# Will this change to a Trainium2 kernel pass its check?

The kernel runs 3 model parts in a row (bertl, olmo1, exaone) on the 8 cores of one Trainium2 chip. It is written with Tile and Bass and kept as a source tree under src/, which a build step joins into one file. The check builds it, runs it in the instruction-level simulator with the race detector on, and compares the outputs with a reference. The source before the change passes.

## The change

~~~diff
--- a/src/bertl/attend.py
+++ b/src/bertl/attend.py
@@ -26,7 +26,7 @@
     def score(u):
         b, i = divmod(u, 3)
         soft.room(u)
-        if u > 3:
+        if u == 4:
             fill(k, bank[1 + u % 2 * 2], 1)
         for h in range(2):
             e = slice(h * 64, h * 64 + 64)
@@ -69,8 +69,8 @@
         score(3)
         score(4)
         made.up(values(k, 1, bank[6]))
+        score(5)
         soft.turn(3)
-        score(5)
         nc.tensor.wait_ge(out_ve.sem, ve["v1"])
         nc.tensor.wait_ge(soft.recip.sem, 3)
         mix(0)
--- a/src/exaone/ffn.py
+++ b/src/exaone/ffn.py
@@ -1,25 +1,23 @@
 from src.common.base import ACT, ALU, P
 from src.common.order import after, end
 from src.exaone.config import B
-def project(k, weights, bank):
-    for j in range(4):
-        for kt in range(16):
-            ins = k.nc.tensor.matmul(bank[:, j * B : (j + 1) * B], weights(kt)[:, j * P : (j + 1) * P], k.t["e_x1h"][:, kt * B : (kt + 1) * B], start=kt == 0, stop=kt == 15)
-    return ins
-def gate(k):
-    nc, t, pe, ac, bank = k.nc, k.t, k.pe[3], k.ac[3], k.bank[4]
-    with k.section("e_gate") as ends:
-        pe.up(project(k, lambda kt: t["e_wg"][:, kt, :], bank))
-        after(nc.scalar, pe)
-        ac.up(nc.scalar.activation(t["e_sg"][:].rearrange("p j i -> p (j i)"), bank[:, 0:64], ACT.Silu))
-        end(ends, pe, t["e_wg"], t["e_x1h"])
-        end(ends, ac, t["e_sg"], bank)
-def up(k):
-    nc, t, pe, ve, bank = k.nc, k.t, k.pe[3], k.ve[3], k.bank[5]
-    with k.section("e_up") as ends:
-        pe.up(project(k, lambda kt: t[f"e_wu{kt // 4}"][:, kt % 4, :], bank))
+def run(k):
+    nc, t = k.nc, k.t
+    pe, ve, ac = k.pe[3], k.ve[3], k.ac[3]
+    banks = {"g": k.bank[4], "u": k.bank[5]}
+    with k.section("e_ffn") as ends:
+        for n, bank in banks.items():
+            for j in range(4):
+                for kt in range(16):
+                    w = t["e_wg"][:, kt, :] if n == "g" else t[f"e_wu{kt // 4}"][:, kt % 4, :]
+                    ins = nc.tensor.matmul(bank[:, j * B : (j + 1) * B], w[:, j * P : (j + 1) * P], t["e_x1h"][:, kt * B : (kt + 1) * B], start=kt == 0, stop=kt == 15)
+            pe.up(ins)
+        nc.scalar.wait_ge(pe.sem, 1)
+        ac.up(nc.scalar.activation(t["e_sg"][:].rearrange("p j i -> p (j i)"), banks["g"][:, 0:64], ACT.Silu))
         after(nc.vector, pe)
-        ve.up(nc.vector.tensor_tensor(t["e_hid"][:, :, 0:B], bank[:, 0:64].rearrange("p (j i) -> p j i", i=B), t["e_sg"][:], ALU.mult))
-        end(ends, pe, *(t[f"e_wu{i}"] for i in range(4)), t["e_x1h"])
-        end(ends, ve, t["e_sg"], t["e_hid"], bank)
+        after(nc.vector, ac)
+        ve.up(nc.vector.tensor_tensor(t["e_hid"][:, :, 0:B], banks["u"][:, 0:64].rearrange("p (j i) -> p j i", i=B), t["e_sg"][:], ALU.mult))
+        end(ends, pe, t["e_wg"], *(t[f"e_wu{i}"] for i in range(4)), t["e_x1h"])
+        end(ends, ac, banks["g"])
+        end(ends, ve, t["e_sg"], t["e_hid"], banks["u"])
 
--- a/src/exaone/out.py
+++ b/src/exaone/out.py
@@ -1,7 +1,7 @@
 from src.common.base import ACT, ALU, BF, P
 from src.common.order import after, end
 from src.exaone.config import B, EPS, SUM, quad
-def partial(k, name, tiles, moving, to):
+def partial(k, name, tiles, moving):
     nc, t = k.nc, k.t
     pe, ve, ac = k.pe[3], k.ve[3], k.ac[3]
     bank = k.bank[5]
@@ -13,8 +13,8 @@
         for engine, copy, by, quarters in ((nc.vector, nc.vector.tensor_copy, ve, (0, 1)), (nc.scalar, nc.scalar.copy, ac, (2, 3))):
             after(engine, pe)
             for q in quarters:
-                by.up(copy(t[to][0:B, q, :], bank[32 * q : 32 * q + B, :]))
-            end(ends, by, t[to], bank)
+                by.up(copy(t["e_part"][:, q, :], bank[32 * q : 32 * q + B, :]))
+            end(ends, by, t["e_part"], bank)
         end(ends, pe, *(t[w] for w in tiles), t[moving])
 def total(k, name, parts):
     nc, t = k.nc, k.t
--- a/src/exaone/plan.py
+++ b/src/exaone/plan.py
@@ -9,7 +9,7 @@
     rows += [(f"e_wo{i}", (192 + 4 * i) * KB, (P, 2048), BF, "o_ffnA", "e_out") for i in range(2)]
     rows += [("e_wg", 135 * KB, (P, 16, 512), BF, "e_qkv", "e_ffn"), *((f"e_wu{i}", (151 + 4 * i if i < 3 else 19) * KB, (P, 4, 512), BF, "e_attend" if i < 3 else "e_out", "e_ffn") for i in range(4))]
     rows += [(f"e_wd{i}", (3 + 4 * i) * KB, (P, 2048), BF, "e_flip", "e_close") for i in range(4)]
-    rows += [("e_xr", 167 * KB, (P, 4, 512), BF, "o_closeA", "e_qkv"), ("e_parts0", 171 * KB, (P, 4, 512), BF, "o_closeA", "e_norm"), ("e_parts1", 167 * KB, (P, 4, 512), BF, "e_attend", "e_close")]
+    rows += [("e_xr", 167 * KB, (P, 4, 512), BF, "o_closeA", "e_qkv"), ("e_parts0", 171 * KB, (P, 4, 512), BF, "o_closeA", "e_norm"), ("e_parts1", 167 * KB, (P, 4, 512), BF, "e_ffn", "e_close")]
     rows += [("e_x1", 175 * KB, (P, 512), F32, "e_qkv", "e_close"), ("e_y", 179 * KB, (P, 512), F32, "e_out", "e_close"), ("e_part", 196 * KB, (16, 4, 512), BF, "e_rows", "e_close")]
     rows += [(f"e_g{n}", (182 + i) * KB, (P, 512), BF, "o_closeA", "e_close") for i, n in enumerate("am")]
     rows += [("e_qb", 200 * KB, (P, 16, 32), BF, "o_ffnA", "e_attend"), ("e_xT", 201 * KB, (P, 17, 16), BF, "o_ffnA", "e_qkv")]
--- a/src/schedule.py
+++ b/src/schedule.py
@@ -44,7 +44,7 @@
         b_out.spread(k, ("g_a", "b_a"))
         b_out.residual(k)
         e_loads.past(k, "k", 0, 2, gate=(k.pe[0], 1))
-        bridge(k, 5, 9)
+        bridge(k, 5, 8)
         b_out.add(k, "A")
         b_out.norm(k, "A", A)
         b_out.add(k, "B")
@@ -56,7 +56,7 @@
         gather(m, 4, t["b_xgB0"][:], t["b_x1tB0"][:])
     b_out.spread(k, ("g_m", "b_m"))
     o_fold.run(k, "q")
-    bridge(k, 3, 3)
+    bridge(k, 3, 4)
     o_loads.projections(k, "kv", gate=(k.pe[1], 1))
     e_loads.past(k, "k", 2, 3)
     o_loads.output(k)
@@ -111,7 +111,7 @@
             send_later(k, m, 5 + i, y0[n], t[f"b_y0{n}"][:])
         o_attend.second(k)
         e_keys.run(k, 4, 8, by_act=True)
-        bridge(k, 3, 3)
+        bridge(k, 3, 4)
         o_loads.hidden(k, "u", range(8), gate=(k.pe[1], 1))
         o_loads.down(k, 2, 8)
         o_ffn.gates_begin(k)
@@ -154,9 +154,6 @@
 def send_rows(k, m, i, part):
     rows, to = o_close.rows_of((part,)), k.t[f"o_allB{part}"]
     to_first(k, m, i, to[:], lambda r: [(to[rows, r, :], to[rows, 0, :])])
-def send_parts(k, m, i, parts):
-    rows = [parts[16 * r : 16 * r + 16, :, :].rearrange("p q c -> p (q c)") for r in range(8)]
-    to_first(k, m, i, parts[:], lambda r: [(rows[r], rows[0])])
 def send_later(k, m, i, to, own):
     k.nc.sync.dma_start(out=to[0, :, :], in_=own)
     to_first(k, m, i, to[:, :, :], lambda r: [(to[r, :, :], own)])
@@ -188,7 +185,6 @@
         e_qkv.enter(k)
         e_qkv.run(k)
         send_later(k, m, 5, y1, t["o_y1A"][:])
-        k.nc.gpsimd.memset(t["e_parts1"][:], 0.0)
         e_loads.up(k, 0, 3)
         o_ffn.gate_up(k, "B", 8, 9)
         e_attend.turn(k)
@@ -197,7 +193,7 @@
         e_attend.flip(k)
         o_ffn.gate_up(k, "B", 11, 12)
         e_attend.mix(k)
-        e_out.partial(k, "a", ["e_wo0", "e_wo1"], "e_mT", "e_part")
+        e_out.partial(k, "a", ["e_wo0", "e_wo1"], "e_mT")
         gather_rows(m, 4, t["e_parts0"][:], t["e_part"][:])
     e_loads.up(k, 3, 4, gate=(k.pe[2], 1))
     e_loads.down(k, 0, 4)
@@ -212,18 +208,17 @@
         e_out.add_norm(k, "a", True)
         o_ffn.down(k, "B", 1, 0, 1)
         e_out.flip(k)
-        e_ffn.gate(k)
         o_ffn.down(k, "B", 1, 1, 2)
         scatter(m, 1, recv[1:2], send[1:2])
-        e_ffn.up(k)
+        e_ffn.run(k)
         o_ffn.down(k, "B", 2, 0, 1)
-        e_out.partial(k, "m", [f"e_wd{i}" for i in range(4)], "e_hid", "e_parts1")
+        e_out.partial(k, "m", [f"e_wd{i}" for i in range(4)], "e_hid")
+        gather_rows(m, 3, t["e_parts1"][:], t["e_part"][:])
         o_close.run(k, "B", (0,))
+        send_rows(k, m, 4, 0)
+        store_rows(k, None, 0)
         o_ffn.down(k, "B", 2, 1, 2)
         scatter(m, 2, recv[2:3], send[2:3], own=7)
-        send_parts(k, m, 3, t["e_parts1"])
-        send_rows(k, m, 4, 0)
-        store_rows(k, None, 0)
         o_close.run(k, "B", (1,))
         send_rows(k, m, 5, 1)
         store_rows(k, None, 1)
@@ -233,6 +228,6 @@
         send_rows(k, m, 6, 2)
         settle(k, m, 7, send[2:3])
         for q in range(4):
-            k.stores.put(k.outs[2][:, q * 512 : q * 512 + 512], t["e_xb"][32 * q : 32 * q + 16, :], by_act=True)
+            k.stores.put(k.outs[2][:, q * 512 : q * 512 + 512], t["e_xb"][32 * q : 32 * q + 16, :], by_act=q < 2)
         store_rows(k, None, 2)
 
~~~

## Review

The change touches bertl attend order, the bridge counts, the e_ffn section, e_part and e_parts1. What do the lines of the schedule around the bridge counts say about order?

~~~text
$ cat -n src/schedule.py | sed -n '1,80p'
1	from src.bertl import attend as b_attend, close as b_close, ffn as b_ffn, flip as b_flip, loads as b_loads, out as b_out
2	from src.bertl import plan as b_plan
3	from src.bertl.config import A, B, GROUPS, pieces
4	from src.common import consts
5	from src.common.base import BF
6	from src.common.exchange import gather, gather_rows, meeting, scatter, settle
7	from src.common.first import Stores, to_first
8	from src.common.warm import bridge
9	from src.exaone import attend as e_attend, ffn as e_ffn, keys as e_keys, loads as e_loads, out as e_out
10	from src.exaone import plan as e_plan, qkv as e_qkv
11	from src.olmo1 import attend as o_attend, close as o_close, enter as o_enter, ffn as o_ffn, fold as o_fold, loads as o_loads, out as o_out
12	from src.olmo1 import plan as o_plan, qkv as o_qkv, tables as o_tables
13	from src.olmo1.config import PARTS
14	LIFE = ["start", "b_flip", "b_qkv", "b_attend", "b_out", "b_up", "b_down", "b_close", "o_enter", "o_qkv", "o_attend", "o_out", "e_keys"]
15	LIFE += ["o_ffnA", "o_closeA", "e_qkv", "e_attend", "e_flip", "e_mix", "e_out", "e_rows", "e_norm", "e_ffn", "e_close", "o_upB", "o_downB", "o_closeB", "end"]
16	def place(k, arena):
17	    for table in (consts.table("start", "end"), b_plan.table(), o_plan.table(), e_plan.table()):
18	        arena.place(table, LIFE)
19	def run(k):
20	    bertl(k)
21	    group_b(k, olmo1(k))
22	def bertl(k):
23	    t = k.t
24	    out, got = ({n: [t[f"b_{x}{p}"] for p in pieces(n)] for n in "AB"} for x in "sg")
25	    b_loads.first(k)
26	    k.stores = Stores(k)
27	    consts.make(k.nc, t)
28	    with meeting(k, [*got["A"], *got["B"], *(t[f"b_xg{c}"] for c in ("A0", "A1", "B0"))], sems=5) as m:
29	        b_loads.vectors(k)
30	        o_loads.first(k)
31	        e_loads.first(k)
32	        e_qkv.tables(k)
33	        b_loads.hidden(k, gate=(k.pe[2], 3))
34	        b_loads.own(k)
35	        o_loads.projections(k, "q")
36	        bridge(k, 7, 14)
37	        b_flip.run(k)
38	        b_attend.run(k)
39	        b_out.project(k, "A")
40	        scatter(m, 0, got["A"], out["A"])
41	        b_out.project(k, "B")
42	        scatter(m, 1, got["B"], out["B"])
43	        o_tables.columns(k)
44	        b_out.spread(k, ("g_a", "b_a"))
45	        b_out.residual(k)
46	        e_loads.past(k, "k", 0, 2, gate=(k.pe[0], 1))
47	        bridge(k, 5, 9)
48	        b_out.add(k, "A")
49	        b_out.norm(k, "A", A)
50	        b_out.add(k, "B")
51	        b_out.flip(k, "A", A)
52	        for i in range(2):
53	            gather(m, 2 + i, t[f"b_xgA{i}"][:], t[f"b_x1tA{i}"][:])
54	        b_out.norm(k, "B", B)
55	        b_out.flip(k, "B", B)
56	        gather(m, 4, t["b_xgB0"][:], t["b_x1tB0"][:])
57	    b_out.spread(k, ("g_m", "b_m"))
58	    o_fold.run(k, "q")
59	    bridge(k, 3, 3)
60	    o_loads.projections(k, "kv", gate=(k.pe[1], 1))
61	    e_loads.past(k, "k", 2, 3)
62	    o_loads.output(k)
63	    with meeting(k, [*got["A"], t["o_ng0"], t["o_ng1"]], sems=4) as m:
64	        b_ffn.up(k, "A", 0)
65	        b_ffn.up(k, "A", 1)
66	        o_fold.run(k, "k")
67	        for i in range(2):
68	            b_ffn.down(k, "A", 4 * i, 4 * i + 4)
69	            scatter(m, i, got["A"][2 * i : 2 * i + 2], out["A"][2 * i : 2 * i + 2])
70	        b_ffn.up(k, "B", 0)
71	        e_loads.past(k, "k", 3, 4, gate=(k.pe[3], 1))
72	        o_loads.hidden(k, "g", (0, 1))
73	        b_close.add(k, "A")
74	        b_ffn.down(k, "B", 0, 1)
75	        b_close.norm(k, "A")
76	        b_ffn.down(k, "B", 1, 3)
77	        o_enter.norm(k)
78	        b_ffn.down(k, "B", 3, 4)
79	        o_enter.flip(k)
80	        for i in range(2):
~~~

What does the old order of gate, up, partial, send_parts, send_rows and the stores look like in the last part of the schedule?

~~~text
$ cat -n src/schedule.py | sed -n '160,239p'
160	def send_later(k, m, i, to, own):
161	    k.nc.sync.dma_start(out=to[0, :, :], in_=own)
162	    to_first(k, m, i, to[:, :, :], lambda r: [(to[r, :, :], own)])
163	def store_rows(k, y1, part=None):
164	    for q in range(4) if part is None else PARTS[part]:
165	        dst = k.outs[1][:, q * 512 : q * 512 + 512].rearrange("(n r i) c -> n r i c", n=2, i=32)
166	        if part is None:
167	            k.stores.put(dst[0], y1[:, 32 * q : 32 * q + 32, :])
168	        else:
169	            k.stores.put(dst[1].rearrange("r i c -> i r c"), k.t[f"o_allB{part}"][32 * q : 32 * q + 32, :, :])
170	def group_b(k, y0):
171	    t = k.t
172	    send, recv = shares_of(k, "A")
173	    y1 = k.nc.dram_tensor("y1A", [8, 128, 512], BF)
174	    store_y0(k, y0)
175	    with meeting(k, [*recv, t["e_xr"], t["e_parts0"], y1]) as m:
176	        e_loads.queries(k, gate=(k.pe[2], 8))
177	        for i in range(3):
178	            o_ffn.down(k, "A", i)
179	            scatter(m, i, recv[i : i + 1], send[i : i + 1])
180	        o_ffn.gate_up(k, "B", 0, 4)
181	        o_close.run(k, "A", (0, 1, 2))
182	        gather_rows(m, 3, t["e_xr"][:], t["o_y1A"][:])
183	        e_loads.past(k, "v", 0, 4, gate=(k.pe[3], 1))
184	        e_loads.output(k)
185	        e_loads.gains(k)
186	        e_loads.columns(k, "e_wg", "exaone_w_gate")
187	        o_ffn.gate_up(k, "B", 4, 8)
188	        e_qkv.enter(k)
189	        e_qkv.run(k)
190	        send_later(k, m, 5, y1, t["o_y1A"][:])
191	        k.nc.gpsimd.memset(t["e_parts1"][:], 0.0)
192	        e_loads.up(k, 0, 3)
193	        o_ffn.gate_up(k, "B", 8, 9)
194	        e_attend.turn(k)
195	        e_attend.scores(k)
196	        o_ffn.gate_up(k, "B", 9, 11)
197	        e_attend.flip(k)
198	        o_ffn.gate_up(k, "B", 11, 12)
199	        e_attend.mix(k)
200	        e_out.partial(k, "a", ["e_wo0", "e_wo1"], "e_mT", "e_part")
201	        gather_rows(m, 4, t["e_parts0"][:], t["e_part"][:])
202	    e_loads.up(k, 3, 4, gate=(k.pe[2], 1))
203	    e_loads.down(k, 0, 4)
204	    store_rows(k, y1)
205	    o_ffn.gate_up(k, "B", 12, 16)
206	    send, recv = shares_of(k, "B")
207	    with meeting(k, [*recv, t["e_parts1"], *(t[f"o_allB{i}"] for i in range(3))], sems=8) as m:
208	        o_ffn.down(k, "B", 0, 0, 2)
209	        e_out.total(k, "a", "e_parts0")
210	        o_ffn.down(k, "B", 0, 2, 4)
211	        scatter(m, 0, recv[0:1], send[0:1])
212	        e_out.add_norm(k, "a", True)
213	        o_ffn.down(k, "B", 1, 0, 1)
214	        e_out.flip(k)
215	        e_ffn.gate(k)
216	        o_ffn.down(k, "B", 1, 1, 2)
217	        scatter(m, 1, recv[1:2], send[1:2])
218	        e_ffn.up(k)
219	        o_ffn.down(k, "B", 2, 0, 1)
220	        e_out.partial(k, "m", [f"e_wd{i}" for i in range(4)], "e_hid", "e_parts1")
221	        o_close.run(k, "B", (0,))
222	        o_ffn.down(k, "B", 2, 1, 2)
223	        scatter(m, 2, recv[2:3], send[2:3], own=7)
224	        send_parts(k, m, 3, t["e_parts1"])
225	        send_rows(k, m, 4, 0)
226	        store_rows(k, None, 0)
227	        o_close.run(k, "B", (1,))
228	        send_rows(k, m, 5, 1)
229	        store_rows(k, None, 1)
230	        e_out.total(k, "m", "e_parts1")
231	        e_out.add_norm(k, "m", False)
232	        o_close.run(k, "B", (2,))
233	        send_rows(k, m, 6, 2)
234	        settle(k, m, 7, send[2:3])
235	        for q in range(4):
236	            k.stores.put(k.outs[2][:, q * 512 : q * 512 + 512], t["e_xb"][32 * q : 32 * q + 16, :], by_act=True)
237	        store_rows(k, None, 2)
~~~

The schedule showed the old path: memset of e_parts1, partial into it, send_parts. The hazards are e_part overwritten by the second partial while the first gather reads it, e_parts1 memory and zeroing, the meeting and e_parts1's section, the gather_rows counts and the e_ffn counts. What does src/common/exchange.py say?

~~~text
$ cat -n src/common/exchange.py | sed -n '1,80p'
1	from contextlib import contextmanager
2	from src.common.base import GROUP
3	@contextmanager
4	def meeting(k, recvs, stream=None, sems=None):
5	    with k.tc.collective(replica_groups=GROUP, shared_outs=[r[:] for r in recvs], sems=sems or len(recvs), stream=stream) as cc:
6	        yield cc
7	def scatter(cc, i, recvs, sends, own=None):
8	    n = 0
9	    local = {} if own is None else {"local_sem": cc.sems[own]}
10	    for recv, send in zip(recvs, sends):
11	        rest = "f" if len(recv.shape) == 2 else "h f"
12	        n += cc.remote_dma_broadcast_einops(recv[:], send[:], remote_sem=cc.sems[i], rearrange=f"R (S i) {rest} -> S (R i) {rest}", sizes={"i": 16}, **local)
13	    cc.wait_inc(cc.sems[i], n, acquire=[recv[:] for recv in recvs])
14	def settle(k, cc, own, sends):
15	    for send in sends:
16	        cc.wait_inc(cc.sems[own], k.nc.gpsimd.remote_dma_broadcast_local_sem_inc, acquire_for_writing=[send[:]], block_collective=True)
17	def gather(cc, i, recv, send):
18	    to = "S p R f" if recv.shape[1] == 8 else "S R p f"
19	    n = cc.remote_dma_broadcast_einops(recv, send, remote_sem=cc.sems[i], repeat="R p f -> " + to)
20	    cc.wait_inc(cc.sems[i], n, acquire=[recv])
21	def gather_rows(cc, i, recv, send):
22	    if send.shape[0] == 16:
23	        n = cc.remote_dma_broadcast_einops(recv, send, remote_sem=cc.sems[i], repeat="R i q f -> S (R i) q f")
24	    else:
25	        n = 0
26	        for q in range(4):
27	            n += cc.remote_dma_broadcast_einops(recv[:, q, :], send[32 * q : 32 * q + 16, :], remote_sem=cc.sems[i], repeat="R i f -> S (R i) f")
28	    cc.wait_inc(cc.sems[i], n, acquire=[recv])
~~~

The new e_ffn uses after, end, up and wait_ge on shared counters. How are those helpers defined, and what does after wait for, compared with the literal wait on pe.sem at 1?

~~~text
$ cat -n src/common/order.py | sed -n '1,80p'
1	from contextlib import contextmanager
2	class Count:
3	    def __init__(self, tc, name):
4	        self.sem, self.n, self.past = tc.alloc_semaphore(name), 0, 0
5	    def up(self, ins, by=1):
6	        ins.then_inc(self.sem, by)
7	        self.n += by
8	        return self.n
9	class Kit:
10	    def __init__(self, tc, ins, outs):
11	        self.tc, self.nc, self.ins, self.outs = tc, tc.nc, ins, outs
12	        for name, n in (("pe", 4), ("ac", 4), ("ve", 5), ("po", 3)):
13	            setattr(self, name, [Count(tc, f"{name}{i}") for i in range(n)])
14	        self.counts = [*self.pe, *self.ac, *self.ve, *self.po]
15	        self.t = {}
16	    @contextmanager
17	    def section(self, name):
18	        for c in self.counts:
19	            c.past, c.n = c.past + c.n, 0
20	        ends, done = [], {}
21	        with self.tc.tile_critical(name=name, done=done):
22	            yield ends
23	            for c in self.counts:
24	                if c.n:
25	                    done[c.sem, c.n] = []
26	            for c, n, tensors in ends:
27	                done.setdefault((c.sem, n), []).extend(x[:] for x in tensors)
28	def end(ends, count, *tensors, at=None):
29	    ends.append((count, count.n if at is None else at, tensors))
30	def after(engine, count):
31	    engine.wait_ge(count.sem, count.n)
~~~

The plan rows decide who shares bytes with e_parts1 and e_part. What are all rows with offsets and lives in this file?

~~~text
$ cat -n src/exaone/plan.py | sed -n '1,50p'
1	from src.common.arena import KB
2	from src.common.base import BF, F32, P
3	def table():
4	    rows = [("e_g", 2048, (P, 64), BF, "start", "b_flip"), ("e_cs", 2176, (P, 2, 32), BF, "start", "b_flip"), ("e_tab", 206 * KB + 512, (P, 2, 64), F32, "start", "e_qkv")]
5	    rows += [(f"e_kp{i}", (19 + 4 * i) * KB, (P, 4, 8, 64), BF, "b_up", "e_keys") for i in range(4)]
6	    rows += [(f"e_kT{i}", (3 + 4 * i) * KB, (P, 4, 512), BF, "e_keys", "e_attend") for i in range(4)]
7	    rows += [(f"e_vp{i}", (19 + 4 * i) * KB, (P, 4, 8, 64), BF, "o_ffnA", "e_mix") for i in range(4)]
8	    rows += [(f"e_w{n}", at * KB, (P, 16, m), BF, "o_ffnA", "e_qkv") for n, at, m in (("q", 151, 256), ("k", 159, 64), ("v", 161, 64))]
9	    rows += [(f"e_wo{i}", (192 + 4 * i) * KB, (P, 2048), BF, "o_ffnA", "e_out") for i in range(2)]
10	    rows += [("e_wg", 135 * KB, (P, 16, 512), BF, "e_qkv", "e_ffn"), *((f"e_wu{i}", (151 + 4 * i if i < 3 else 19) * KB, (P, 4, 512), BF, "e_attend" if i < 3 else "e_out", "e_ffn") for i in range(4))]
11	    rows += [(f"e_wd{i}", (3 + 4 * i) * KB, (P, 2048), BF, "e_flip", "e_close") for i in range(4)]
12	    rows += [("e_xr", 167 * KB, (P, 4, 512), BF, "o_closeA", "e_qkv"), ("e_parts0", 171 * KB, (P, 4, 512), BF, "o_closeA", "e_norm"), ("e_parts1", 167 * KB, (P, 4, 512), BF, "e_attend", "e_close")]
13	    rows += [("e_x1", 175 * KB, (P, 512), F32, "e_qkv", "e_close"), ("e_y", 179 * KB, (P, 512), F32, "e_out", "e_close"), ("e_part", 196 * KB, (16, 4, 512), BF, "e_rows", "e_close")]
14	    rows += [(f"e_g{n}", (182 + i) * KB, (P, 512), BF, "o_closeA", "e_close") for i, n in enumerate("am")]
15	    rows += [("e_qb", 200 * KB, (P, 16, 32), BF, "o_ffnA", "e_attend"), ("e_xT", 201 * KB, (P, 17, 16), BF, "o_ffnA", "e_qkv")]
16	    rows += [("e_mT", 201 * KB + 544, (P, 2, 32), BF, "o_ffnA", "e_out"), ("e_hid", 201 * KB + 672, (P, 4, 32), BF, "o_ffnA", "e_close")]
17	    rows += [("e_kn", 201 * KB + 928, (P, 16), BF, "e_attend", "e_attend"), ("e_rs", 201 * KB + 960, (P, 2), F32, "e_qkv", "e_qkv")]
18	    rows += [("e_u", 202 * KB, (P, 2, 64), F32, "e_qkv", "e_qkv"), ("e_v", 202 * KB + 512, (P, 2, 64), F32, "e_qkv", "e_qkv"), ("e_qd", 203 * KB, (P, 2, 2, 64), BF, "e_qkv", "e_attend")]
19	    rows += [("e_vn", 203 * KB + 512, (16, 64), BF, "e_qkv", "e_mix"), ("e_sm", 203 * KB + 640, (P, 8), F32, "e_attend", "e_mix"), ("e_pnm", 203 * KB + 672, (P, 16), BF, "e_attend", "e_flip")]
20	    rows += [("e_pn", 203 * KB + 704, (16, P), BF, "e_flip", "e_mix"), *((f"e_p{i}", (181 - 16 * i) * KB, (P, 4, P), BF, "e_attend", "e_flip") for i in range(2))]
21	    rows += [("e_pT", 179 * KB, (P, 2, 4, P), BF, "e_flip", "e_mix"), ("e_m", 181 * KB, (P, 256), BF, "e_mix", "e_mix")]
22	    rows += [("e_xb", 165 * KB, (P, 512), BF, "e_out", "e_close"), ("e_x1h", 166 * KB, (P, 256), BF, "e_norm", "e_ffn")]
23	    rows += [("e_sg", 166 * KB + 512, (P, 4, 16), BF, "e_ffn", "e_ffn"), ("e_ss", 166 * KB + 640, (P, 2), F32, "e_out", "e_close")]
24	    return rows
~~~

The reorder in bertl attend puts score(5) before turn(3) and drops the fill at u of 5. What do the lines of score and mix wait for, and which banks do they share?

~~~text
$ cat -n src/bertl/attend.py | sed -n '1,80p'
1	from src.bertl.flip import flip, target
2	from src.common.base import ACT, ALU, BF, P
3	from src.common.order import end
4	from src.common.shares import by_core, by_piece
5	from src.common.softmax import Softmax
6	from src.common.warm import fill
7	N = 6
8	def project(k, w, b, bank):
9	    for kt in range(8):
10	        ins = k.nc.tensor.matmul(bank[:, 0:384], k.t[f"b_w{w}"][:, kt, :], k.t[f"b_xt{b}"][:, kt, :], start=kt == 0, stop=kt == 7)
11	    return ins
12	def values(k, b, bank):
13	    for i in range(3):
14	        for kt in range(8):
15	            ins = k.nc.tensor.matmul(bank[:, i * P : (i + 1) * P], k.t[f"b_xt{b}"][:, kt, i * P : (i + 1) * P], k.t["b_wv"][:, kt, :], start=kt == 0, stop=kt == 7)
16	    return ins
17	def run(k):
18	    nc, t, bank = k.nc, k.t, k.bank
19	    soft = Softmax(k, lambda u: 384, lambda u: [b[:, 0:384].unsqueeze(1) for b in bank[1 + u % 2 * 2 : 3 + u % 2 * 2]], [bank[0], bank[7]], t["b_p"], t["b_sm"], t["b_inv"], by_act=(1, 3))
20	    made, mixed = k.pe[2:4]
21	    out_ve, out_ac = k.ve[3], k.ac[1]
22	    ve = {n: i + 1 for i, n in enumerate(("q0", "x3", "x5", "v0", "q1", "v1"))}
23	    ac = {n: i + 1 for i, n in enumerate(("k0", "x4", "k1", "r0", "r1"))}
24	    at = {n: i + 1 for i, n in enumerate(("q0", "k0", "x3", "x4", "x5", "v0", "q1", "k1", "v1"))}
25	    po, ro = (bank[5], bank[1]), (bank[6], bank[2])
26	    def score(u):
27	        b, i = divmod(u, 3)
28	        soft.room(u)
29	        if u > 3:
30	            fill(k, bank[1 + u % 2 * 2], 1)
31	        for h in range(2):
32	            e = slice(h * 64, h * 64 + 64)
33	            ins = nc.tensor.matmul(soft.head(u, h), t[f"b_qt{b}"][e, i * P : (i + 1) * P], t[f"b_kt{b}"][e, :], start=True, stop=True)
34	        soft.scored.up(ins)
35	    def mix(b):
36	        for u in range(3 * b, 3 * b + 3):
37	            nc.tensor.wait_ge(*soft.copied_at(u))
38	        for h in range(2):
39	            e = slice(h * 64, h * 64 + 64)
40	            for j in range(3):
41	                nc.tensor.matmul(po[b][e, 0:384], t[f"b_v{b}"][:, j, e], t[f"b_pT{b}"][:, h, j, :], start=j == 0, stop=j == 2)
42	        for i in range(3):
43	            for h in range(2):
44	                ins = soft.spread(ro[b][h * 64 : h * 64 + 64, i * P : (i + 1) * P], 3 * b + i, h)
45	        mixed.up(ins)
46	    with k.section("b_attend") as ends:
47	        made.up(project(k, "q", 0, bank[5]))
48	        made.up(project(k, "k", 0, bank[6]))
49	        made.up(flip(k, 3, bank[0][:].bitcast(BF)))
50	        nc.tensor.wait_ge(out_ve.sem, ve["q0"])
51	        nc.tensor.wait_ge(out_ac.sem, ac["k0"])
52	        score(0)
53	        score(1)
54	        made.up(flip(k, 4, bank[5][:].bitcast(BF)))
55	        made.up(flip(k, 5, bank[6][:].bitcast(BF)))
56	        made.up(values(k, 0, bank[7]))
57	        nc.tensor.wait_ge(out_ve.sem, ve["x3"])
58	        soft.turn(0)
59	        score(2)
60	        nc.tensor.wait_ge(out_ve.sem, ve["x5"])
61	        nc.tensor.wait_ge(out_ac.sem, ac["x4"])
62	        made.up(project(k, "q", 1, bank[6]))
63	        nc.tensor.wait_ge(out_ve.sem, ve["v0"])
64	        soft.turn(1)
65	        made.up(project(k, "k", 1, bank[5]))
66	        soft.turn(2)
67	        nc.tensor.wait_ge(out_ve.sem, ve["q1"])
68	        nc.tensor.wait_ge(out_ac.sem, ac["k1"])
69	        score(3)
70	        score(4)
71	        made.up(values(k, 1, bank[6]))
72	        soft.turn(3)
73	        score(5)
74	        nc.tensor.wait_ge(out_ve.sem, ve["v1"])
75	        nc.tensor.wait_ge(soft.recip.sem, 3)
76	        mix(0)
77	        soft.turn(4)
78	        soft.turn(5)
79	        fill(k, bank[3], 2)
80	        nc.tensor.wait_ge(soft.recip.sem, N)
~~~

The second partial now writes e_part, which the first gather read. What do partial, total, add_norm and flip in src/exaone/out.py do with e_part, e_parts1 and the banks?

~~~text
$ cat -n src/exaone/out.py | sed -n '1,80p'
1	from src.common.base import ACT, ALU, BF, P
2	from src.common.order import after, end
3	from src.exaone.config import B, EPS, SUM, quad
4	def partial(k, name, tiles, moving, to):
5	    nc, t = k.nc, k.t
6	    pe, ve, ac = k.pe[3], k.ve[3], k.ac[3]
7	    bank = k.bank[5]
8	    with k.section(f"e_partial_{name}") as ends:
9	        for i, w in enumerate(tiles):
10	            for q in range(4):
11	                ins = nc.tensor.matmul(bank[quad(q), :], t[moving][:, i, :], t[w][:, q * 512 : q * 512 + 512], start=i == 0, stop=i == len(tiles) - 1)
12	        pe.up(ins)
13	        for engine, copy, by, quarters in ((nc.vector, nc.vector.tensor_copy, ve, (0, 1)), (nc.scalar, nc.scalar.copy, ac, (2, 3))):
14	            after(engine, pe)
15	            for q in quarters:
16	                by.up(copy(t[to][0:B, q, :], bank[32 * q : 32 * q + B, :]))
17	            end(ends, by, t[to], bank)
18	        end(ends, pe, *(t[w] for w in tiles), t[moving])
19	def total(k, name, parts):
20	    nc, t = k.nc, k.t
21	    pe, ac = k.pe[3], k.ac[3]
22	    bank = k.bank[6]
23	    with k.section(f"e_total_{name}") as ends:
24	        for q in range(4):
25	            ins = nc.tensor.matmul(bank[quad(q), :], t["sel16"][:, SUM], t[parts][:, q, :], start=True, stop=True)
26	        pe.up(ins)
27	        after(nc.scalar, pe)
28	        ac.up(nc.scalar.activation(t["e_xb"][:], bank[:], ACT.Square, accum_out=t["e_ss"][:, 0:1]))
29	        end(ends, pe, t["sel16"], t[parts])
30	        end(ends, ac, bank, t["e_xb"], t["e_ss"])
31	def add_norm(k, name, keep):
32	    nc, t = k.nc, k.t
33	    pe, ve, po = k.pe[3], k.ve[3], k.po[2]
34	    bank, small = k.bank[6], k.bank[7]
35	    ss, y, x1, r = t["e_ss"], t["e_y"], t["e_x1"], t["e_ss"][:, 1:2]
36	    with k.section(f"e_norm_{name}") as ends:
37	        pe.up(nc.tensor.matmul(small[:, 0:1], t["mean4"][:], ss[:, 0:1], start=True, stop=True))
38	        gain = t[f"e_g{name}"]
39	        ve.up(nc.vector.tensor_tensor(y[:, 0:256], bank[:, 0:256], gain[:, 0:256], ALU.mult))
40	        after(nc.vector, pe)
41	        ve.up(nc.vector.tensor_scalar(r, small[:, 0:1], 1.0 / 512, EPS, ALU.mult, ALU.add))
42	        after(nc.gpsimd, ve)
43	        po.up(nc.gpsimd.tensor_tensor(r, r, t["half"][:], ALU.pow))
44	        ve.up(nc.vector.tensor_tensor(y[:, 256:512], bank[:, 256:512], gain[:, 256:512], ALU.mult))
45	        after(nc.vector, ve)
46	        after(nc.vector, po)
47	        ve.up(nc.vector.scalar_tensor_tensor(t["e_xb"][:], y[:], r, x1[:], ALU.mult, ALU.add))
48	        end(ends, ve, t["e_xb"], gain, bank, small)
49	        if keep:
50	            ve.up(nc.vector.scalar_tensor_tensor(x1[:], y[:], r, x1[:], ALU.mult, ALU.add))
51	        end(ends, pe, t["mean4"])
52	        end(ends, ve, ss, y, x1)
53	        end(ends, po, t["half"])
54	def flip(k):
55	    nc, t = k.nc, k.t
56	    pe, ve = k.pe[3], k.ve[3]
57	    with k.section("e_flip_x") as ends:
58	        bank = k.bank[4][:].bitcast(BF)
59	        for b in range(4):
60	            ins = nc.tensor.transpose(bank[:, b * P : (b + 1) * P], t["e_xb"][:, b::4], t["ident"][:])
61	        pe.up(ins)
62	        after(nc.vector, pe)
63	        src = bank[:, 0:512].rearrange("p (b q i) -> p b q i", b=4, q=4)[:, :, :, 0:B]
64	        ve.up(nc.vector.tensor_copy(t["e_x1h"][:].rearrange("p (q b i) -> p b q i", q=4, b=4), src))
65	        end(ends, pe, t["e_xb"], t["ident"])
66	        end(ends, ve, t["e_x1h"], k.bank[4])
~~~

The reorder in bertl attend hinges on Softmax. What do room, scored, turn and copied_at wait for, and could score(5) ahead of turn(3) block or overwrite?

~~~text
$ cat -n src/common/softmax.py | sed -n '1,80p'
1	from src.common.base import ACT, ALU, BF, P, X
2	class Softmax:
3	    def __init__(self, k, width, scores, tbank, p, sm, inv, by_act=()):
4	        self.k, self.width, self.scores, self.tbank, self.p, self.sm, self.inv = k, width, scores, tbank, p, sm, inv
5	        self.max_at = {}
6	        self.scored, self.flipped = k.pe[0:2]
7	        self.maxed, self.recip, self.copied = k.ve[0:3]
8	        self.exped, self.copied_act = k.ac[0], k.ac[2]
9	        self.by_act = by_act
10	    def copied_at(self, u):
11	        n = sum(v in self.by_act for v in range(u + 1))
12	        return (self.copied_act.sem, n) if u in self.by_act else (self.copied.sem, u + 1 - n)
13	    def head(self, u, h):
14	        xs = self.scores(u)
15	        return xs[h % len(xs)][:, h // len(xs), :]
16	    def room(self, u):
17	        if u >= 2:
18	            self.k.nc.tensor.wait_ge(self.exped.sem, 2 * u - 2)
19	    def best(self, u):
20	        nc, h = self.k.nc, 0
21	        nc.vector.wait_ge(self.scored.sem, u + 1)
22	        if u >= 2:
23	            nc.vector.wait_ge(self.exped.sem, 2 * u - 2)
24	        for x in self.scores(u):
25	            n = x.shape[1]
26	            at = self.maxed.up(nc.vector.tensor_reduce(self.sm[:, u % 2, h : h + n], x, X, ALU.max, negate=True))
27	            self.max_at |= {(u, h + i): at for i in range(n)}
28	            h += n
29	    def expo(self, u):
30	        nc, m = self.k.nc, self.width(u)
31	        if u >= 2:
32	            nc.scalar.wait_ge(self.flipped.sem, u - 1)
33	            nc.scalar.wait_ge(self.recip.sem, u - 1)
34	        for h in range(2):
35	            nc.scalar.wait_ge(self.maxed.sem, self.max_at[u, h])
36	            sums = self.sm[:, u % 2, 2 + h : 3 + h]
37	            self.exped.up(nc.scalar.activation(self.p[:, u % 2, h, 0:m], self.head(u, h), ACT.Exp, bias=self.sm[:, u % 2, h : h + 1], scale=1.0, accum_out=sums))
38	    def inverse(self, u):
39	        nc = self.k.nc
40	        nc.vector.wait_ge(self.exped.sem, 2 * u + 2)
41	        with nc.allow_low_precision(reason="operand of a matmul with the identity"):
42	            self.recip.up(nc.vector.reciprocal(self.inv[:, u, :], self.sm[:, u % 2, 2:4]))
43	    def turn(self, u, wait=True):
44	        nc, m = self.k.nc, self.width(u)
45	        if wait:
46	            nc.tensor.wait_ge(self.exped.sem, 2 * u + 2)
47	        if u >= 2:
48	            nc.tensor.wait_ge(*self.copied_at(u - 2))
49	        bank = self.tbank[u % len(self.tbank)][:].bitcast(BF)
50	        for h in range(2):
51	            for j in range(0, m, P):
52	                ins = nc.tensor.transpose(bank[:, h * m + j : h * m + j + P], self.p[:, u % 2, h, j : j + P], self.k.t["ident"][:])
53	        self.flipped.up(ins)
54	    def copy(self, u, out):
55	        nc, m = self.k.nc, self.width(u)
56	        src = self.tbank[u % len(self.tbank)][:].bitcast(BF)[:, 0 : 2 * m].rearrange("p (h j c) -> p h j c", h=2, c=P)
57	        if u in self.by_act:
58	            nc.scalar.wait_ge(self.flipped.sem, u + 1)
59	            self.copied_act.up(nc.scalar.copy(out, src))
60	        else:
61	            nc.vector.wait_ge(self.flipped.sem, u + 1)
62	            self.copied.up(nc.vector.tensor_copy(out, src))
63	    def spread(self, out, u, h):
64	        lhs = self.inv[:, u, h : h + 1].to_broadcast([P, out.shape[0]])
65	        return self.k.nc.tensor.matmul(out, lhs, self.k.t["ident"][:], start=True, stop=True, skip_group_check=True)
~~~

The score and mix closures were shown up to line 80. What do the vector and scalar sides of b_attend do in lines 80 to 140, in which order relative to the tensor engine?

~~~text
$ cat -n src/bertl/attend.py | sed -n '80,140p'
80	        nc.tensor.wait_ge(soft.recip.sem, N)
81	        mix(1)
82	        mixed.up(fill(k, bank[4], 4))
83	        def queries(b):
84	            nc.vector.wait_ge(made.sem, at[f"q{b}"])
85	            out_ve.up(nc.vector.tensor_scalar(t[f"b_qt{b}"][:], bank[6 if b else 5][:, 0:384], t["b_bq"][:], 0.125, ALU.add, ALU.mult))
86	        def keep_values(b):
87	            nc.vector.wait_ge(made.sem, at[f"v{b}"])
88	            out_ve.up(nc.vector.tensor_tensor(t[f"b_v{b}"][:], bank[6 if b else 7][:, 0:384].rearrange("p (i c) -> p i c", i=3), t["b_bv"][:].unsqueeze(1).to_broadcast([P, 3, P]), ALU.add))
89	        def keep_x(engine, copy, count, i, src):
90	            engine.wait_ge(made.sem, at[f"x{i}"])
91	            count.up(copy(target(k, i), src[:].bitcast(BF).rearrange("p (k c) -> p k c", k=8)))
92	        def copy(u):
93	            b, i = divmod(u, 3)
94	            soft.copy(u, t[f"b_pT{b}"][:, :, :, i * P : (i + 1) * P])
95	        def keep_mix(b):
96	            nc.vector.wait_ge(mixed.sem, b + 1)
97	            nc.vector.wait_ge(out_ac.sem, ac[f"r{b}"])
98	            for i, s, lo, hi in ((0, 0, 0, 256), (1, 0, 256, 384)) if b == 0 else ((1, 4, 0, 128), (2, 0, 128, 384)):
99	                to = by_piece(t["b_mixT"][:, 2 * i : 2 * i + 2, :].rearrange("p c r -> p (c r)"), 2)[:, s : s + (hi - lo) // 32]
100	                k.ve[4].up(nc.vector.tensor_tensor(to, by_core(po[b][:, lo:hi], 2), by_core(t[f"b_r{b}"][:, lo:hi], 2), ALU.mult))
101	        queries(0)
102	        keep_x(nc.vector, nc.vector.tensor_copy, out_ve, 3, bank[0])
103	        soft.best(0)
104	        soft.best(1)
105	        keep_x(nc.vector, nc.vector.tensor_copy, out_ve, 5, bank[6])
106	        soft.inverse(0)
107	        keep_values(0)
108	        copy(0)
109	        soft.best(2)
110	        soft.inverse(1)
111	        queries(1)
112	        soft.inverse(2)
113	        copy(2)
114	        soft.best(3)
115	        soft.best(4)
116	        keep_values(1)
117	        soft.inverse(3)
118	        soft.best(5)
119	        soft.inverse(4)
120	        copy(4)
121	        keep_mix(0)
122	        soft.inverse(5)
123	        copy(5)
124	        keep_mix(1)
125	        def keys(b):
126	            nc.scalar.wait_ge(made.sem, at[f"k{b}"])
127	            out_ac.up(nc.scalar.activation(t[f"b_kt{b}"][:], bank[5 if b else 6][:, 0:384], ACT.Identity, bias=t["b_bk"][:], scale=1.0))
128	        def keep_inverse(b):
129	            nc.scalar.wait_ge(mixed.sem, b + 1)
130	            out_ac.up(nc.scalar.copy(t[f"b_r{b}"][:], ro[b][:, 0:384]))
131	        keys(0)
132	        keep_x(nc.scalar, nc.scalar.copy, out_ac, 4, bank[5])
133	        for u in range(3):
134	            soft.expo(u)
135	        copy(1)
136	        keys(1)
137	        for u in range(3, N):
138	            soft.expo(u)
139	            if u == 4:
140	                copy(3)
~~~

The plan puts e_part at 196 KB until e_close and partial now fills it a second time; plan and order files did not show when a remote send frees its source. Which library lines define the collective context of Tile and its treatment of sources of broadcasts?

~~~text
$ grep -rnE 'shared_outs|acquire_for_writing|block_collective|wait_entry_barrier|class \w*Collective\w*' lib/concourse/tile.py
(library or docs, not printed)
~~~

The last grep pointed to lib/concourse/tile.py for the collective context. What does its description say about sources, arrivals, and the time when a source may be overwritten?

~~~text
$ cat -n lib/concourse/tile.py | sed -n '603,682p'
(library or docs, not printed)
~~~

The collective text says a send without local_sem gets a completion semaphore of Tile's own, so e_part is held until its first gather has read it. Which tiles of olmo1 with group B lie near 167 and 196 KB?

~~~text
$ cat -n src/olmo1/plan.py | sed -n '19,55p'
19	    rows += [("o_wo", 131 * KB, (P, 2, 2048), BF, "b_out", "o_out")]
20	    for n, x, at in (("A", "s", (123, 127)), ("A", "g", (107, 111)), ("B", "s", (147, 151)), ("B", "g", (99, 103))):
21	        rows += [(f"o_{x}{n}{h}", at[h] * KB, (P, 2048), BF, "o_attend", "o_out") for h in range(2)]
22	    rows += [(f"o_wg{i}", (35 + 4 * i) * KB, (P, 2, 1024), BF, "o_qkv", "o_upB") for i in range(8)]
23	    rows += [(f"o_wu{i}", (67 + 4 * i) * KB, (P, 2, 1024), BF, "o_ffnA", "o_upB") for i in range(8)]
24	    rows += [(f"o_wd{j}", (99 + 4 * j) * KB, (P, 2048), BF, "o_ffnA", "o_downB") for j in range(8)]
25	    rows += [("o_gm", 183 * KB, (P, 512), BF, "o_attend", "o_out"), ("o_vec", 200 * KB, (4, 512), BF, "o_qkv", "o_out"), ("o_hid", 131 * KB, (P, 8, 256), BF, "o_ffnA", "o_downB")]
26	    rows += [("o_u", 196 * KB, (P, 512), F32, "o_out", "e_keys")]
27	    rows += [("o_sgA", 163 * KB, (P, 8, 256), BF, "o_ffnA", "o_ffnA")]
28	    rows += [("o_sg", 163 * KB, (P, 2, 256), BF, "o_closeA", "o_upB")]
29	    for i, n in enumerate("AB"):
30	        rows += [
31	            (f"o_yd{n}", (202 + i) * KB, (P, 512), BF, "o_enter", "o_out"),
32	            (f"o_x1{n}", (175 + 2 * i) * KB, (P, 512), F32, "o_out", "o_close" + n),
33	            (f"o_h2{n}", (179 + i) * KB, (P, 512), BF, "o_out", "o_ffnA"),
34	            *((f"o_ht{n}{c}", (181 + i) * KB + 512 * c, (P, 256), BF, "o_out", "o_ffnA") for c in range(2)),
35	            *((f"o_hg{n}{c}", ((184 if i else 167) + 4 * c) * KB, (P, 8, 256), BF, "e_keys" if i else "o_out", "o_upB" if i else "o_ffnA") for c in range(2)),
36	            (f"o_st{n}", 205 * KB + 832 + 64 * i, (P, 12), F32, "o_out", "o_out"),
37	        ]
38	    rows += [("o_y1A", 164 * KB, (P, 512), BF, "o_closeA", "end")]
39	    for i in range(3):
40	        rows += [(f"o_allB{i}", (59 + 8 * i) * KB, (P, 8, 512), BF, "o_downB", "end")]
41	        for n, first, last, base in (("A", "o_ffnA", "o_closeA", 135), ("B", "o_downB", "o_closeB", 35)):
42	            rows += [(f"o_d{x}{n}{i}", (base + at + (0, 4, 6)[i]) * KB, (P, 2, 512 if i else 1024), BF, first, last) for x, at in (("s", 0), ("g", 8))]
43	    return rows
~~~

Rows 39 to 42 place group B shares from 35 KB, away from 167 and 196 KB, and o_allB from 59 KB. Does the check confirm that every hazard stays closed?

## Verdict

1. e_part (196 KB) is now written twice. The gather_rows into e_parts0 passes no local_sem, so Tile itself keeps track of when that send is done (collective text in tile.py), and the second partial should wait for its read.
2. e_parts1 (167 KB) lost its memset and got a later life. The plan rows read show e_xr and o_hgA0 there before; group B shares start at 35 KB. gather_rows fills 8 x 16 = 128 rows before total reads them.
3. Sem 3 has one set of arrivals, from gather_rows; sem 7 stays with scatter 2 and settle.
4. e_ffn: pe reaches 1 after the gate matmuls and 2 after the up matmuls; scalar waits for 1, vector for pe 2 and ac 1. The end calls release bank 4 at ac 1 and bank 5 at ve 1.
5. b_attend: score(5) waits for exped 8, which expo(3) gives without turn(3); banks 3 and 4 are then written, and the score matmuls carry start=True with or without the fill. Expo(5) still waits for flipped 4.
6. The heaviest risk is e_part, and it is closed.

Forecast: passes.

## The check

~~~text
tile_stack_bertl_olmo1_exaone.py: 41 modules, 1873 lines
Relative error of output 0 in the simulator: 3.572e-03
Relative error of output 1 in the simulator: 6.363e-03
Relative error of output 2 in the simulator: 9.200e-03
1 passed
~~~

## What the pass rests on

The check printed 1 passed with three small relative errors, so no hazard fired. The new e_ffn section merges two sections, so Tile no longer orders the Silu before the product between them. Does the race detector report e_sg once the vector engine's wait on ac is taken away?

In src/exaone/ffn.py the vector engine's wait on ac orders its read of e_sg behind the scalar engine's Silu, which writes e_sg. Before the change, e_ffn.gate released e_sg at its ac count and Tile ordered the product in e_ffn.up behind that; inside one critical section, this wait is what does so. Without it the vector engine waits for pe 2, which says nothing of the scalar engine, since Silu waits for pe 1 and nobody on the tensor engine waits for Silu. The kernel should fail with a data race on e_sg.

~~~diff
--- a/src/exaone/ffn.py
+++ b/src/exaone/ffn.py
@@ -15,7 +15,6 @@
         nc.scalar.wait_ge(pe.sem, 1)
         ac.up(nc.scalar.activation(t["e_sg"][:].rearrange("p j i -> p (j i)"), banks["g"][:, 0:64], ACT.Silu))
         after(nc.vector, pe)
-        after(nc.vector, ac)
         ve.up(nc.vector.tensor_tensor(t["e_hid"][:, :, 0:B], banks["u"][:, 0:64].rearrange("p (j i) -> p j i", i=B), t["e_sg"][:], ALU.mult))
         end(ends, pe, t["e_wg"], *(t[f"e_wu{i}"] for i in range(4)), t["e_x1h"])
         end(ends, ac, banks["g"])
~~~

The build should succeed, and the race detector should stop the run with a RaceCondition between the scalar engine's Silu write of e_sg and the vector engine's tensor_tensor read of it in e_ffn: a data race.

~~~text
tile_stack_bertl_olmo1_exaone.py: 41 modules, 1872 lines
E   concourse.bass_interp.WorkerRaceCondition: Worker process crashed during simulation: 1 (exit code 1), 2 (exit code 1), 3 (exit code 1), 4 (exit code 1), 5 (exit code 1), 6 (exit code 1), 7 (exit code 1), 8 (exit code 1)
E   Worker 1 raised bass_rust.RaceCondition: Single-core race (core 0)
E   READ(timed_kernel/e_sg_334) without proper synchronization with prior op WRITE(timed_kernel/e_sg_334) which is Activation instruction #158, but this READ is only synchronized with Activation instructions through #156.
E   Prior Instruction I-4568 : ACT Activation wait:S[ac3]>=26 out=[dt.bfloat16@timed_kernel/e_sg_334_set:[[64, 128], [1, 64]]] in=[dt.float32@bank4_set:[[512, 128], [1, 64]], 0, 1, 0] func=ActivationFunctionType.Silu  update:S[ac3]++1 layer=timed_kernel
E   Current Instruction I-4570 : DVE TensorTensor wait:S[pe3]>=44 out=[dt.bfloat16@timed_kernel/e_hid_318_set:[[128, 128], [32, 4], [1, 16]]] in=[dt.float32@bank5_set:[[512, 128], [1, 64]], dt.bfloat16@timed_kernel/e_sg_334_set:[[64, 128], [1, 64]]] op=AluOpType.mult  update:S[ve3]++1 layer=timed_kernel
E   Prior WRITE AP: PhysicalAccessPattern(ap=[[64, 128], [1, 64]], offset=0, dtype=dt.bfloat16, dynamic_ap_info=None, memref='timed_kernel/e_sg_334', memsetref='timed_kernel/e_sg_334_set', shape_register=None, bass_ap=None)
E   Current READ AP: PhysicalAccessPattern(ap=[[64, 128], [1, 64]], offset=0, dtype=dt.bfloat16, dynamic_ap_info=None, memref='timed_kernel/e_sg_334', memsetref='timed_kernel/e_sg_334_set', shape_register=None, bass_ap=None)
E   Shadow view of prior WRITE:2403
E   Shadow view of current READ:2403
E   Prior Instruction Traceback:
E     File "test_sim_stack_bertl_olmo1_exaone.py", line 1161, in test_tile_stack_bertl_olmo1_exaone
E       _rtest()
E     File "test_sim_stack_bertl_olmo1_exaone.py", line 867, in test_tile_stack_bertl_olmo1_exaone
E       _ret = tile_stack_bertl_olmo1_exaone_kernel(tc, ins, outs)
E     File "src/main.py:22, in tile_stack_bertl_olmo1_exaone_kernel
E       schedule__run(k)
E     File "src/schedule.py:21, in schedule__run
E       schedule__group_b(k, schedule__olmo1(k))
E     File "src/schedule.py:213, in schedule__group_b
E       exaone_ffn__run(k)
E     File "src/exaone/ffn.py:16, in exaone_ffn__run
E       ac.up(nc.scalar.activation(t["e_sg"][:].rearrange("p j i -> p (j i)"), banks["g"][:, 0:64], common_base__ACT.Silu))
E   Current Instruction Traceback:
E     File "test_sim_stack_bertl_olmo1_exaone.py", line 1161, in test_tile_stack_bertl_olmo1_exaone
E       _rtest()
E     File "test_sim_stack_bertl_olmo1_exaone.py", line 867, in test_tile_stack_bertl_olmo1_exaone
E       _ret = tile_stack_bertl_olmo1_exaone_kernel(tc, ins, outs)
E     File "src/main.py:22, in tile_stack_bertl_olmo1_exaone_kernel
E       schedule__run(k)
E     File "src/schedule.py:21, in schedule__run
E       schedule__group_b(k, schedule__olmo1(k))
E     File "src/schedule.py:213, in schedule__group_b
E       exaone_ffn__run(k)
E     File "src/exaone/ffn.py:18, in exaone_ffn__run
E       ve.up(nc.vector.tensor_tensor(t["e_hid"][:, :, 0:exaone_config__B], banks["u"][:, 0:64].rearrange("p (j i) -> p j i", i=exaone_config__B), t["e_sg"][:], common_base__ALU.mult))
E   caused by RuntimeError: in instruction I-4570: OpDebugInfo(OpDebugInfoData { op_name: None, tensorizer_id: None, filename: Some("tile_stack_bertl_olmo1_exaone.py"), lineno: Some(905), bass_funcname: Some("exaone_ffn__run"), kernel_name: Some("test_tile_stack_bertl_olmo1_exaone:timed_kernel"), 
E   (The other workers' errors are in this exception's `raised`, and on stderr.)
1 failed
~~~

## Why

The merged e_ffn section in src/exaone/ffn.py holds both the Silu on the scalar engine, which writes e_sg, and the product on the vector engine, which reads it. The changed kernel passed with after(nc.vector, ac) ahead of the product. Without that line the product waited on pe3 alone, and the race detector raised RaceCondition on core 0: the read of e_sg was synchronized with Activation instructions through #156, while the Silu was #158. The runs isolate this wait only; the second write of e_part, the dropped memset and the moved score(5) were never undone singly. The product held where e_sg was ordered by the Silu's ac count, listed by a separate section before the change or waited for inside the merged one, and failed inside the merged one with the pe wait alone.

Read before the verdict: src/schedule.py:1-80, src/schedule.py:160-239, src/common/exchange.py:1-80, src/common/order.py:1-80, src/exaone/plan.py:1-50, src/bertl/attend.py:1-80, src/exaone/out.py:1-80, src/common/softmax.py:1-80, src/bertl/attend.py:80-140, lib/concourse/tile.py:603-682, src/olmo1/plan.py:19-55.
